# Will this change to a Trainium2 kernel pass its check?

The kernel runs 3 model parts in a row (sana, mpt1b, qwenmoe) on the 8 cores of one Trainium2 chip. It is written with Tile and Bass and kept as a source tree under src/, which a build step joins into one file. The check builds it, runs it in the instruction-level simulator with the race detector on, and compares the outputs with a reference. The source before the change passes.

## The change

~~~diff
--- a/src/common/matmul.py
+++ b/src/common/matmul.py
@@ -2,5 +2,6 @@
     end = len(lhs) - 1
     for t, l in enumerate(lhs):
         for out, w in outs:
-            kn.nc.tensor.matmul(out, lhsT=l, rhs=w[t], start=first and t == 0, stop=last and t == end)
+            one = kn.nc.tensor.matmul(out, lhsT=l, rhs=w[t], start=first and t == 0, stop=last and t == end)
+    return one
 
--- /dev/null
+++ b/src/common/order.py
@@ -0,0 +1,5 @@
+from concourse import mybir
+WAIT = mybir.DependencyInfo(mybir.DependencyClass.Sync, mybir.DependencyReason.DATA)
+def hold(kn, engine, event, reason):
+    kn.tc.add_manual_dep(engine.nop().ins, event.ins.name, WAIT, reason=reason)
+
--- a/src/common/stream.py
+++ b/src/common/stream.py
@@ -1,12 +1,13 @@
 from src.common.base import BF16, P
+from src.common.order import hold
 RING = 12
-DESCRIPTOR = 2048
+DESCRIPTOR = 1024
 def cut(src):
     run = 2 * src.shape[-1]
     return {"max_dma_last_dim": DESCRIPTOR} if run > DESCRIPTOR and run % DESCRIPTOR == 0 else {}
 class Stream:
     def __init__(self, kn):
-        self.tc, self.nc, self.turn = kn.tc, kn.nc, 0
+        self.kn, self.tc, self.nc, self.turn = kn, kn.tc, kn.nc, 0
         self.ring = [kn.tc.alloc_semaphore(f"stream{i}") for i in range(RING)]
     def load(self, pieces, queue=None):
         queue = queue or self.nc.sync
@@ -20,6 +21,8 @@
                 for sem, (_, loads) in zip(sems, group):
                     for dst, src in loads:
                         queue.dma_start(out=dst, in_=src, **cut(src)).then_inc(sem, 16)
+    def hold(self, event):
+        hold(self.kn, self.nc.sync, event, "loads keep clear of the exchange")
 class Weights:
     def __init__(self, kn, name, cuts, columns):
         self.cuts, self.tiles = list(zip(cuts, cuts[1:])), []
--- a/src/mpt1b/mlp.py
+++ b/src/mpt1b/mlp.py
@@ -8,7 +8,7 @@
     w, h, r = kn["mpt_up"], kn.tile("m_hid", [P, UP], BF16), kn["m_rstd", ("m_x2", s)][:]
     lhs = [kn["g1"][:, s, k, :] for k in range(KT)]
     for i, a in enumerate(halves):
-        accumulate(kn, lhs, [(a[:], [w[k][:, i * HALF : (i + 1) * HALF] for k in range(KT)])])
+        kn.kept["event", "m_up", s] = accumulate(kn, lhs, [(a[:], [w[k][:, i * HALF : (i + 1) * HALF] for k in range(KT)])])
         kn.nc.scalar.activation(out=h[:, i * HALF : (i + 1) * HALF], in_=a[:], func=ACTF.Gelu_apprx_tanh, scale=r)
     return h
 def turn_hidden(kn, s, h):
--- a/src/mpt1b/oproj.py
+++ b/src/mpt1b/oproj.py
@@ -7,7 +7,7 @@
 def project(kn, s):
     acc = kn.psum("acc", [P, COLS], F32)
     w = kn["mpt1b_o"]
-    accumulate(kn, [kn["g0"][:, s, k, :] for k in range(KT)], [(acc[:], [w[k] for k in range(KT)])])
+    kn.kept["event", "m_o", s] = accumulate(kn, [kn["g0"][:, s, k, :] for k in range(KT)], [(acc[:], [w[k] for k in range(KT)])])
     x2 = kn["m_x2"][:, s, :]
     kn.nc.vector.tensor_tensor(out=x2, in0=kn["x3"][:, s, 0:COLS], in1=acc[:], op=ALU.add)
     norm.send_stats(kn, ("m_x2", s), x2)
--- a/src/mpt1b/plan.py
+++ b/src/mpt1b/plan.py
@@ -3,7 +3,7 @@
     "mpt1b_q": ("r3", 0, 1), "mpt1b_k": ("r3", ROWS, 1), "mpt1b_v": ("r3", 2 * ROWS, 1), "mpt1b_o": ("r4", 0, 1),
     "mpt_up": ("r1", 0, 1), "mpt_down": ("r2", 0, 1),
     "m_qk": ("b", 0, 2), "m_v": ("b", 2048, 1), "m_kt": ("b", 3584, 1), "m_qt": ("b", 5120, 3), "m_p": ("b", 6656, 4), "m_pt": ("b", 9728, 2),
-    "m_hid": ("b", 0, 2), "m_hid_t": ("b", 4096, 2), "m_part": ("a", 0, 2),
+    "m_hid": ("b", 0, 2), "m_hid_t": ("b", 4096, 2), "m_part": ("r4", 0, 2),
     "m_x2": ("c", 0, 1), "y1": ("c", 4480, 3), "m_rows": ("c", 6720, 2), "m_cols": ("c", 7744, 5),
     "slope": ("con", 1952, 1), "slope_row": ("con", 1984, 1), "place": ("con", 2496, 1),
     "m_max": ("con", 3264, 4), "m_sum": ("con", 3392, 4), "m_rstd": ("con", 3520, 6), "gains": ("d", 1152, 1),
--- a/src/mpt1b/qkv.py
+++ b/src/mpt1b/qkv.py
@@ -9,7 +9,7 @@
     accs = [kn.psum("acc", [P, COLS], F32) for _ in range(3)]
     r = kn["m_rstd", ("x3", s)][:]
     weights = [[kn[f"mpt1b_{n}"][k] for k in range(KT)] for n in "qkv"]
-    accumulate(kn, [kn["g1"][:, s, k, :] for k in range(KT)], [(a[:], w) for a, w in zip(accs, weights)])
+    kn.kept["event", "m_qkv", s] = accumulate(kn, [kn["g1"][:, s, k, :] for k in range(KT)], [(a[:], w) for a, w in zip(accs, weights)])
     qk = kn.tile("m_qk", [P, 2 * COLS], BF16)
     kn.nc.vector.tensor_scalar(out=qk[:, 0:COLS], in0=accs[0][:], scalar1=r, scalar2=SCALE, op0=ALU.mult, op1=ALU.mult)
     kn.evac.scale(qk[:, COLS:], accs[1][:], r, "act")
--- a/src/qwenmoe/plan.py
+++ b/src/qwenmoe/plan.py
@@ -1,6 +1,6 @@
 ROWS = 16 * 256 * 2
 PLACES = {
-    "qwenmoe_q": ("r3", 0, 1), "qwenmoe_k": ("r3", ROWS, 1), "qwenmoe_v": ("r3", 2 * ROWS, 1), "q_wo": ("r4", 0, 1),
+    "qwenmoe_q": ("r3", 0, 1), "qwenmoe_k": ("r3", ROWS, 1), "qwenmoe_v": ("r3", 2 * ROWS, 1), "q_wo": ("r1", 0, 1),
     "key_t": ("kt", 0, 1), "k_raw": ("a", 0, 4), "values": ("x", 0, 1), "q_ht": ("st", 2112, 1),
     "q_bias": ("b", 8192, 1), "q_cos": ("d", 0, 1), "q_sin": ("d", 256, 1), "q_p": ("con", 1984, 1), "sum_tmp": ("con", 768, 1), "eye16": ("con", 768, 1),
 }
--- a/src/sana/plan.py
+++ b/src/sana/plan.py
@@ -7,6 +7,6 @@
     "sana_qt": ("b", 5120, 2), "state": ("b", 6656, 1), "key_sum": ("b", 7424, 1), "den": ("b", 7456, 2), "scaled": ("b", 7520, 1),
     "xn": ("c", 0, 2), "res": ("c", 0, 1), "x3": ("c", 4480, 1),
     "rows0": ("c", 6720, 1), "rows1": ("c", 7488, 1), "rows2": ("c", 8256, 1), "rows3": ("c", 9024, 1), "rows4": ("c", 9792, 1),
-    "sana_g_m": ("d", 0, 1), "sana_b_m": ("d", 576, 1), "x_own": ("r3", 0, 1), "b_o": ("r3", 2240, 1),
+    "sana_g_m": ("d", 0, 1), "sana_b_m": ("d", 576, 1), "x_own": ("kt", 0, 1), "b_o": ("kt", 2240, 1),
 }
 
--- a/src/schedule.py
+++ b/src/schedule.py
@@ -28,7 +28,6 @@
     load(loads.up(kn))
     for prepare in (state.prepare, down.prepare, keys.prepare, attend.prepare, kn.const.attention):
         prepare(kn)
-    load(keys.load(kn, i) for i in range(4))
     load(loads.down(kn))
     load(norms.gain_loads(kn) + attend.slope_loads(kn))
     load(mpt_loads.qkv(kn))
@@ -48,28 +47,18 @@
     mix.send_mix(kn, 2, mixes[2])
     mixes[3] = mix.mix(kn, 3, qkv.turn_queries(kn, qs[3]))
     mix.send_mix(kn, 3, mixes[3])
-    keys.turn(kn, 0, "act")
-    keys.turn(kn, 1, "dve")
-    keys.turn(kn, 2, "act")
-    keys.turn(kn, 3, "dve")
-    kn.stream.load(keys.load(kn, i) for i in range(4, 8))
-    kn.stream.load(mpt_loads.output(kn))
-    kn.stream.load(mpt_loads.up(kn))
     oproj.project_out(kn, 0)
     oproj.project_out(kn, 1)
     oproj.project_out(kn, 2)
     up.send_normal(kn, 0, up.second_norm(kn, 0))
     oproj.project_out(kn, 3)
     up.send_normal(kn, 1, up.second_norm(kn, 1))
-    keys.turn(kn, 4, "act")
     up.send_normal(kn, 2, up.second_norm(kn, 2))
-    keys.turn(kn, 5, "dve")
     up.send_normal(kn, 3, up.second_norm(kn, 3))
     hs = {0: up.up(kn, 0)}
     for s in range(1, 4):
         hs[s] = up.up(kn, s)
         up.send_hidden(kn, s - 1, hs[s - 1])
-    keys.turn(kn, 6, "act")
     up.send_hidden(kn, 3, hs[3])
     down.down(kn, 0)
     down.down(kn, 1)
@@ -77,17 +66,16 @@
     norms.send_normal(kn, "h1", 0, norms.first(kn, 0))
     down.down(kn, 3)
     norms.send_normal(kn, "h1", 1, norms.first(kn, 1))
-    keys.turn(kn, 7, "act")
     norms.send_normal(kn, "h1", 2, norms.first(kn, 2))
-    for s in range(4):
-        down.send_rows(kn, s)
-        down.store(kn, s)
 def mpt1b(kn):
     mpt_qkv.prepare(kn)
     mpt_oproj.prepare(kn)
     qk, ps = {}, {}
     qk[0] = mpt_qkv.project(kn, 0)
     attend.slope_rows(kn)
+    kn.stream.hold(kn["event", "m_qkv", 0])
+    kn.stream.load(mpt_loads.output(kn))
+    kn.stream.load(mpt_loads.up(kn))
     for s in range(3):
         if s < 2:
             qk[s + 1] = mpt_qkv.project(kn, s + 1)
@@ -96,18 +84,26 @@
         if s:
             attend.send_mix(kn, s - 1, ps[s - 1])
     attend.send_mix(kn, 2, ps[2])
+    for s in range(3):
+        mpt_oproj.project(kn, s)
+    for s in range(3):
+        norms.send_normal(kn, "m_h2", s, norms.second(kn, s))
+    hs = {0: mpt_mlp.up(kn, 0)}
+    kn.stream.hold(kn["event", "m_up", 0])
     kn.stream.load(mpt_loads.down(kn))
-    kn.stream.load(q_loads.values(kn))
+    kn.stream.load(keys.load(kn, i) for i in range(4))
+    hs[1] = mpt_mlp.up(kn, 1)
+    for s in range(4):
+        down.send_rows(kn, s)
+        down.store(kn, s)
+    mpt_mlp.turn_hidden(kn, 0, hs[0])
+    mpt_mlp.down(kn, 0)
+    for i, engine in enumerate(("act", "dve", "act", "dve")):
+        keys.turn(kn, i, engine)
+    kn.stream.load(keys.load(kn, i) for i in range(4, 8))
     kn.stream.load(q_loads.small(kn))
     kn.stream.load(q_loads.qkv(kn))
-    for s in range(3):
-        mpt_oproj.project(kn, s)
-    kn.stream.load(q_loads.output(kn))
-    for s in range(3):
-        norms.send_normal(kn, "m_h2", s, norms.second(kn, s))
-    hs = {0: mpt_mlp.up(kn, 0), 1: mpt_mlp.up(kn, 1)}
-    mpt_mlp.turn_hidden(kn, 0, hs[0])
-    mpt_mlp.down(kn, 0)
+    kn.stream.load(q_loads.values(kn))
     mpt_mlp.turn_hidden(kn, 1, hs[1])
     mpt_mlp.down(kn, 1)
     out.reduce(kn, 0)
@@ -116,10 +112,13 @@
     return hs[2]
 def last(kn, hidden):
     q_qkv.project(kn)
+    kn.stream.load(q_loads.output(kn))
     mpt_mlp.turn_hidden(kn, 2, hidden)
     q_qkv.rotate(kn)
     q_attend.new_score(kn)
     mpt_mlp.down(kn, 2)
+    for i, engine in enumerate(("act", "dve", "act", "dve")):
+        keys.turn(kn, 4 + i, engine)
     q_qkv.masked(kn)
     out.reduce(kn, 1)
     for s in range(2):
~~~

## Review

The change moves loads, moves placements, adds a manual dependency and halves the DMA descriptor. What order does src/schedule.py, from line 81 to line 141, set for the mpt1b and last stages?

~~~text
$ cat -n src/schedule.py | sed -n '81,141p'
81	    norms.send_normal(kn, "h1", 2, norms.first(kn, 2))
82	    for s in range(4):
83	        down.send_rows(kn, s)
84	        down.store(kn, s)
85	def mpt1b(kn):
86	    mpt_qkv.prepare(kn)
87	    mpt_oproj.prepare(kn)
88	    qk, ps = {}, {}
89	    qk[0] = mpt_qkv.project(kn, 0)
90	    attend.slope_rows(kn)
91	    for s in range(3):
92	        if s < 2:
93	            qk[s + 1] = mpt_qkv.project(kn, s + 1)
94	        mpt_qkv.turn_qk(kn, s, qk[s])
95	        ps[s] = [attend.scores(kn, s, h) for h in range(2)]
96	        if s:
97	            attend.send_mix(kn, s - 1, ps[s - 1])
98	    attend.send_mix(kn, 2, ps[2])
99	    kn.stream.load(mpt_loads.down(kn))
100	    kn.stream.load(q_loads.values(kn))
101	    kn.stream.load(q_loads.small(kn))
102	    kn.stream.load(q_loads.qkv(kn))
103	    for s in range(3):
104	        mpt_oproj.project(kn, s)
105	    kn.stream.load(q_loads.output(kn))
106	    for s in range(3):
107	        norms.send_normal(kn, "m_h2", s, norms.second(kn, s))
108	    hs = {0: mpt_mlp.up(kn, 0), 1: mpt_mlp.up(kn, 1)}
109	    mpt_mlp.turn_hidden(kn, 0, hs[0])
110	    mpt_mlp.down(kn, 0)
111	    mpt_mlp.turn_hidden(kn, 1, hs[1])
112	    mpt_mlp.down(kn, 1)
113	    out.reduce(kn, 0)
114	    q_norm.send_normal(kn)
115	    hs[2] = mpt_mlp.up(kn, 2)
116	    return hs[2]
117	def last(kn, hidden):
118	    q_qkv.project(kn)
119	    mpt_mlp.turn_hidden(kn, 2, hidden)
120	    q_qkv.rotate(kn)
121	    q_attend.new_score(kn)
122	    mpt_mlp.down(kn, 2)
123	    q_qkv.masked(kn)
124	    out.reduce(kn, 1)
125	    for s in range(2):
126	        out.send_rows(kn, s)
127	    scores = q_attend.scores(kn)
128	    q_attend.softmax(kn, scores)
129	    out.reduce(kn, 2)
130	    out.send_rows(kn, 2)
131	    q_attend.values(kn)
132	    q_oproj.project(kn)
133	    for s in range(3):
134	        out.store(kn, s)
135	    q_oproj.finish(kn)
136	def run(kn):
137	    with kn.tc.manual_schedule():
138	        head(kn)
139	        sana(kn)
140	        last(kn, mpt1b(kn))
141	        kn.ex.settle()
~~~

Lines 82 to 84 of src/schedule.py send down rows before mpt1b starts; the change moves that behind mpt_mlp.up, and moves the key turns and loads. How does src/common/exchange.py order remote writes, readers and counts?

~~~text
$ cat -n src/common/exchange.py | sed -n '1,27p'
1	from collections import deque
2	from src.common.base import GROUPS
3	DEPTH = 4
4	class Exchange:
5	    def __init__(self, kn, stack, sets, shared):
6	        self.cc = stack.enter_context(kn.tc.collective(replica_groups=GROUPS, sems=sets + DEPTH, shared_outs=shared))
7	        self.free, self.ring = list(self.cc.sems[DEPTH:]), deque(self.cc.sems[:DEPTH])
8	        self.sets, self.leaving = {}, deque()
9	        self.sent = kn.nc.gpsimd.remote_dma_broadcast_local_sem_inc
10	    def send(self, key, dst, src, pattern, sizes=None, spread="repeat"):
11	        one = self.sets.get(key)
12	        if one is None:
13	            self.settle(DEPTH - 1)
14	            one = self.sets[key] = {"landed": self.free.pop(0), "left": self.ring[0], "due": 0, "sources": []}
15	            self.ring.rotate(-1)
16	            self.leaving.append(one)
17	        one["due"] += self.cc.remote_dma_broadcast_einops(
18	            dst, src, remote_sem=one["landed"], local_sem=one["left"], sizes=sizes, **{spread: pattern}
19	        )
20	        one["sources"].append(src)
21	    def arrived(self, key, buffers):
22	        self.cc.wait_inc(self.sets[key]["landed"], self.sets[key]["due"], acquire=buffers)
23	    def settle(self, leave=0):
24	        while len(self.leaving) > leave:
25	            one = self.leaving.popleft()
26	            n = self.sent * len(one["sources"])
27	            self.cc.wait_inc(one["left"], n, acquire_for_writing=one["sources"], block_collective=True)
~~~

In the exchange, settle waits for left counts. Hazard A: shared bytes in kt, r1, r4. Who writes and reads key_t, k_raw, x_own, b_o, q_wo, mpt1b_o, mpt_up, m_part and values, in which files and lines?

~~~text
$ grep -rnE 'key_t|k_raw|x_own|b_o\b|q_wo|mpt1b_o|mpt_up|m_part|"values"|mpt_down' src
src/mpt1b/mlp.py:8:    w, h, r = kn["mpt_up"], kn.tile("m_hid", [P, UP], BF16), kn["m_rstd", ("m_x2", s)][:]
src/mpt1b/mlp.py:20:    w, ht = kn["mpt_down"], kn["m_hid_t", s]
src/mpt1b/mlp.py:23:    part = kn.tile("m_part", [P, D], BF16)
src/mpt1b/plan.py:3:    "mpt1b_q": ("r3", 0, 1), "mpt1b_k": ("r3", ROWS, 1), "mpt1b_v": ("r3", 2 * ROWS, 1), "mpt1b_o": ("r4", 0, 1),
src/mpt1b/plan.py:4:    "mpt_up": ("r1", 0, 1), "mpt_down": ("r2", 0, 1),
src/mpt1b/plan.py:6:    "m_hid": ("b", 0, 2), "m_hid_t": ("b", 4096, 2), "m_part": ("a", 0, 2),
src/mpt1b/loads.py:12:    return Weights(kn, "mpt1b_o", (0, 8, KT), COLS).pieces(lambda a, b, t: [(t[:], src[:, a:b, :])])
src/mpt1b/loads.py:15:    return Weights(kn, "mpt_up", range(0, KT + 1, step), UP).pieces(lambda a, b, t: [(t[:], w[:, a:b, :])])
src/mpt1b/loads.py:18:    return Weights(kn, "mpt_down", range(UP // P + 1), D).pieces(lambda a, b, t: [(t[:], src[:, a:b, :])])
src/mpt1b/oproj.py:9:    w = kn["mpt1b_o"]
src/qwenmoe/plan.py:3:    "qwenmoe_q": ("r3", 0, 1), "qwenmoe_k": ("r3", ROWS, 1), "qwenmoe_v": ("r3", 2 * ROWS, 1), "q_wo": ("r4", 0, 1),
src/qwenmoe/plan.py:4:    "key_t": ("kt", 0, 1), "k_raw": ("a", 0, 4), "values": ("x", 0, 1), "q_ht": ("st", 2112, 1),
src/qwenmoe/loads.py:11:    return Weights(kn, "q_wo", (0, 1, 2), D).pieces(lambda a, b, t: [(t[:], src[:, a:b, :])])
src/qwenmoe/loads.py:13:    t = kn.keep("values", [P, PAIRS, 2, E], BF16)
src/qwenmoe/attend.py:40:    acc, cache = kn.psum("aux", [P, HEADS, SEQS], F32), kn["values"]
src/qwenmoe/oproj.py:8:    part, w, mix = scratch.view(kn, "part"), kn["q_wo"], scratch.view(kn, "mix")
src/qwenmoe/keys.py:7:    kn.keep("key_t", [P, P, QUARTER], BF16)
src/qwenmoe/keys.py:9:    raw = kn.keep("k_raw", [P, STEP, E], BF16, slot=i)
src/qwenmoe/keys.py:13:    raw, ps = kn["k_raw", i], kn.psum("tp", [P, STEP, P], BF16)
src/qwenmoe/keys.py:16:    kn.evac.copy(kn["key_t"][:, :, i * STEP : (i + 1) * STEP], ps[:].rearrange("e j p -> e p j"), engine)
src/qwenmoe/keys.py:18:    return kn["key_t"][:, 4 * pair : 4 * pair + 4, :].rearrange("e q j -> e (q j)")
src/sana/plan.py:10:    "sana_g_m": ("d", 0, 1), "sana_b_m": ("d", 576, 1), "x_own": ("r3", 0, 1), "b_o": ("r3", 2240, 1),
src/sana/oproj.py:7:    x, b = kn.keep("x_own", [P, 4, COLS], BF16), kn.keep("b_o", [P, COLS], BF16)
src/sana/oproj.py:12:    return [(x, out), (b, spread_own(kn, b, kn.ins["sana_b_o"]))]
src/sana/oproj.py:15:    kn.nc.gpsimd.tensor_tensor(out=res[:], in0=kn["x_own"][:], in1=kn["b_o"][:].unsqueeze(1).to_broadcast([P, 4, COLS]), op=ALU.add)
~~~

Hazard A, in kt: src/qwenmoe/keys.py line 7 keeps key_t, and src/sana/oproj.py line 15 reads x_own and b_o, now also in kt. Which lines under docs describe tiles at fixed offsets that overlap, and a tile read after a later overlapping allocation?

~~~text
$ grep -rnE 'sbuf_pool|[Oo]verlap|tile_critical|manual_schedule|add_manual_dep|SbufPool' docs
(library or docs, not printed)
~~~

For hazard A, line 48 of the Tile page speaks of tiles placed by hand that overlap, so writes rather than allocation seem to set the order. What exactly do lines 28 to 66 say of the first write?

~~~text
$ cat -n docs/trainium-docs/programming-models/02-tile.md | sed -n '28,66p'
(library or docs, not printed)
~~~

The page showed that a first write waits for the last use of tiles written earlier on its bytes; key_t is first written in keys.turn, after src/sana/oproj.py line 15 reads x_own. Hazard B: the tenants of region c, where m_rows, m_cols and y1 of mpt1b are written. Who writes and reads these?

~~~text
$ grep -rnE 'rows[0-9{]|m_rows|m_cols|"y1"|x3|"cols"|ROWS|"res"|\("x"' src
src/mpt1b/plan.py:1:ROWS = 16 * 256 * 2
src/mpt1b/plan.py:3:    "mpt1b_q": ("r3", 0, 1), "mpt1b_k": ("r3", ROWS, 1), "mpt1b_v": ("r3", 2 * ROWS, 1), "mpt1b_o": ("r4", 0, 1),
src/mpt1b/plan.py:7:    "m_x2": ("c", 0, 1), "y1": ("c", 4480, 3), "m_rows": ("c", 6720, 2), "m_cols": ("c", 7744, 5),
src/mpt1b/attend.py:5:ROWS = 33
src/mpt1b/attend.py:7:    slope = kn.keep("slope", [ROWS, HEADS], BF16)
src/mpt1b/attend.py:11:    place = kn.keep("place", [ROWS, SLOTS, P], BF16)
src/mpt1b/attend.py:16:    row = kn.keep("slope_row", [ROWS, HEADS, P], BF16)
src/mpt1b/attend.py:17:    kn.nc.vector.tensor_copy(out=row[:], in_=kn["slope"][:].unsqueeze(2).to_broadcast([ROWS, HEADS, P]))
src/mpt1b/attend.py:38:    mix = kn.tile("m_cols", [P, HEADS, P], BF16)
src/mpt1b/qkv.py:10:    r = kn["m_rstd", ("x3", s)][:]
src/mpt1b/out.py:9:    y = kn.keep("y1", [P, COLS], BF16, slot=s)
src/mpt1b/out.py:14:    kn.ex.send(("y1", s), rows(kn, s), kn["y1", s][:], "R p c -> S p (R c)")
src/mpt1b/out.py:15:    kn.ex.arrived(("y1", s), [rows(kn, s)])
src/mpt1b/norms.py:10:    mv, h = norm.gathered(kn, (key, s)), kn.tile("m_rows", [P, COLS], BF16)
src/mpt1b/norms.py:16:    send(kn, (key, s), kn["g1"][:, s], turn(kn, h, "m_cols", 2, "act", ways=2), spread=16)
src/mpt1b/norms.py:18:    return center(kn, "x3", s, kn["x3"][:, s, 0:COLS], 0)
src/mpt1b/oproj.py:12:    kn.nc.vector.tensor_tensor(out=x2, in0=kn["x3"][:, s, 0:COLS], in1=acc[:], op=ALU.add)
src/main.py:24:            kn.kept["x", s] = kn.arena.tile("x", [P, 2240], BF16, part=s, at=4480 * s)
src/main.py:27:        kn.ex = Exchange(kn, stack, SETS, [kn[t][:] for t in ("g0", "g1", "stats", "q_ht", ("x", 0), ("x", 1), ("x", 2), ("x", 3))])
src/qwenmoe/norm.py:5:ROWS = 32
src/qwenmoe/norm.py:7:    y = kn["y1", 0]
src/qwenmoe/norm.py:9:    h = kn.tile("m_rows", [P, COLS], BF16)
src/qwenmoe/norm.py:10:    kn.nc.vector.tensor_tensor(out=h[0:ROWS, :], in0=y[0:ROWS, :], in1=kn["gains"][0:ROWS, 2, :], op=ALU.mult)
src/qwenmoe/norm.py:11:    ps = transpose.blocks(kn, h[0:ROWS, :], 2, rows=ROWS, ways=2)
src/qwenmoe/norm.py:12:    out = kn.tile("m_cols", [P, 2, SEQS], BF16)
src/qwenmoe/plan.py:1:ROWS = 16 * 256 * 2
src/qwenmoe/plan.py:3:    "qwenmoe_q": ("r3", 0, 1), "qwenmoe_k": ("r3", ROWS, 1), "qwenmoe_v": ("r3", 2 * ROWS, 1), "q_wo": ("r4", 0, 1),
src/qwenmoe/plan.py:4:    "key_t": ("kt", 0, 1), "k_raw": ("a", 0, 4), "values": ("x", 0, 1), "q_ht": ("st", 2112, 1),
src/sana/down.py:6:    kn.keep("x3", [P, 4, COLS], BF16)
src/sana/down.py:10:    x3 = kn["x3"][:, s, :]
src/sana/down.py:11:    kn.nc.vector.tensor_tensor(out=x3, in0=kn["res"][:, s, :], in1=acc[:], op=ALU.add)
src/sana/down.py:13:        norm.send_stats(kn, ("x3", s), x3[:, 0:256])
src/sana/down.py:15:    x, x3 = kn["x", s], kn["x3"][:, s, :]
src/sana/down.py:16:    kn.ex.send(("y0", s), x[:, 0:2048], x3[:, 0:256], "R p c -> S p (R c)")
src/sana/down.py:17:    kn.ex.send(("y0", s), x[:, 2048:], x3[:, 256:COLS], "R p c -> S p (R c)")
src/sana/mix.py:21:    send(kn, ("mix", s), kn["g0"][:, s], turn(kn, rows, "cols", 3, "act"), tail=E)
src/sana/plan.py:6:    "sana_k": ("b", 0, 1), "sana_v": ("b", 2304, 1), "cols": ("b", 0, 5),
src/sana/plan.py:8:    "xn": ("c", 0, 2), "res": ("c", 0, 1), "x3": ("c", 4480, 1),
src/sana/plan.py:9:    "rows0": ("c", 6720, 1), "rows1": ("c", 7488, 1), "rows2": ("c", 8256, 1), "rows3": ("c", 9024, 1), "rows4": ("c", 9792, 1),
src/sana/up.py:15:    dve, x2 = kn.nc.vector, kn["res"][:, s, :]
(45 lines in all)
~~~

Hazard B narrows: down.send_rows sends x3 slices, and y1 of mpt1b lies at c 4480 like x3, while settle leaves up to 3 keys unwaited. When does src/mpt1b/out.py write y1?

~~~text
$ cat -n src/mpt1b/out.py | sed -n '1,17p'
1	from src.common.base import ALU, BF16, F32, P
2	from src.common.stream import DESCRIPTOR
3	from src.mpt1b.config import COLS, D
4	from src.mpt1b.mlp import received
5	def reduce(kn, s):
6	    acc, got = kn.psum("aux", [P, COLS], F32), received(kn, s)
7	    for r in range(8):
8	        kn.nc.tensor.matmul(acc[:], lhsT=kn.const.ident[:], rhs=got[:, r, :], start=r == 0, stop=r == 7)
9	    y = kn.keep("y1", [P, COLS], BF16, slot=s)
10	    kn.nc.vector.tensor_tensor(out=y[:], in0=kn["m_x2"][:, s, :], in1=acc[:], op=ALU.add)
11	def rows(kn, s):
12	    return kn["g1"][:, s, 0:16, :].rearrange("p k t -> p (k t)")
13	def send_rows(kn, s):
14	    kn.ex.send(("y1", s), rows(kn, s), kn["y1", s][:], "R p c -> S p (R c)")
15	    kn.ex.arrived(("y1", s), [rows(kn, s)])
16	def store(kn, s):
17	    kn.nc.sync.dma_start(out=kn.outs[1][s * P : (s + 1) * P, :], in_=rows(kn, s), max_dma_last_dim=DESCRIPTOR)
~~~

For hazard B, src/mpt1b/out.py first writes y1 at line 10, in reduce. Which sends, tiles and engines does src/mpt1b/mlp.py use in up, turn_hidden and down, between the y0 sends and y1?

~~~text
$ cat -n src/mpt1b/mlp.py | sed -n '1,32p'
1	from src.common import transpose
2	from src.common.base import ACTF, BF16, F32, P
3	from src.common.matmul import accumulate
4	from src.mpt1b.config import COLS, D, KT, UP
5	HALF = 512
6	def up(kn, s):
7	    halves = [kn.psum("acc", [P, HALF], F32) for _ in range(2)]
8	    w, h, r = kn["mpt_up"], kn.tile("m_hid", [P, UP], BF16), kn["m_rstd", ("m_x2", s)][:]
9	    lhs = [kn["g1"][:, s, k, :] for k in range(KT)]
10	    for i, a in enumerate(halves):
11	        accumulate(kn, lhs, [(a[:], [w[k][:, i * HALF : (i + 1) * HALF] for k in range(KT)])])
12	        kn.nc.scalar.activation(out=h[:, i * HALF : (i + 1) * HALF], in_=a[:], func=ACTF.Gelu_apprx_tanh, scale=r)
13	    return h
14	def turn_hidden(kn, s, h):
15	    ps = transpose.blocks(kn, h, UP // P)
16	    ht = kn.keep("m_hid_t", [P, UP // P, P], BF16, slot=s)
17	    for i, e in enumerate(("dve", "act")):
18	        kn.evac.copy(ht[:, 4 * i : 4 * i + 4, :], ps[:, 4 * i : 4 * i + 4, :], e)
19	def down(kn, s):
20	    w, ht = kn["mpt_down"], kn["m_hid_t", s]
21	    if s == 2:
22	        kn.ex.settle(2)
23	    part = kn.tile("m_part", [P, D], BF16)
24	    for c in range(0, D, HALF):
25	        acc = kn.psum("acc", [P, HALF], F32)
26	        accumulate(kn, [ht[:, k, :] for k in range(UP // P)], [(acc[:], [w[k][:, c : c + HALF] for k in range(UP // P)])])
27	        kn.evac.copy(part[:, c : c + HALF], acc[:], ("dve", "act")[c // HALF % 2])
28	    got = received(kn, s)
29	    kn.ex.send(("part", s), got, part[:].rearrange("p (r c) -> p r c", c=COLS), "R p S c -> S p R c", spread="rearrange")
30	    kn.ex.arrived(("part", s), [got])
31	def received(kn, s):
32	    return kn["g0"][:, s, 0:16, :].rearrange("p (r c) t -> p r (c t)", c=2)
~~~

Between the y0 sends and y1 stand the sends of part 0 and part 1; each new key settles to 3, so y0 2 and y0 3, both reading tile x3, stay unsettled when reduce(0) first writes y1. Which send in src/qwenmoe/norm.py comes next and does it depend on y1?

~~~text
$ cat -n src/qwenmoe/norm.py | sed -n '1,20p'
1	from src.common import norm, transpose
2	from src.common.base import ALU, BF16, F32, P
3	from src.common.columns import send
4	from src.qwenmoe.config import COLS, EPS, SEQS, TOKENS
5	ROWS = 32
6	def send_normal(kn):
7	    y = kn["y1", 0]
8	    norm.send_stats(kn, ("q_x", 0), y[:], TOKENS)
9	    h = kn.tile("m_rows", [P, COLS], BF16)
10	    kn.nc.vector.tensor_tensor(out=h[0:ROWS, :], in0=y[0:ROWS, :], in1=kn["gains"][0:ROWS, 2, :], op=ALU.mult)
11	    ps = transpose.blocks(kn, h[0:ROWS, :], 2, rows=ROWS, ways=2)
12	    out = kn.tile("m_cols", [P, 2, SEQS], BF16)
13	    kn.evac.copy(out[:], ps[:, :, TOKENS], "dve")
14	    send(kn, ("q_h", 0), kn["q_ht"], out, spread=16)
15	def scale(kn):
16	    mv = norm.gathered(kn, ("q_x", 0), SEQS)
17	    mean, var, r = mv[0:SEQS, 0:1], mv[0:SEQS, 1:2], kn.tile("rstd", [P, 1], F32)
18	    kn.nc.vector.scalar_tensor_tensor(out=r[0:SEQS], in0=mean, scalar=mean, in1=var, op0=ALU.mult, op1=ALU.add)
19	    norm.rstd(kn, r[0:SEQS], r[0:SEQS], EPS)
20	    return r[0:SEQS]
~~~

src/qwenmoe/norm.py line 8 sends stats of y1 slot 0 right after out.reduce(0), and line 14 sends q_h. The settle of y0 2 and y0 3 would stand behind the first write of y1. Which docs lines speak of local_sem sends, their sources, tiles reused before the wait, or a deadlock from a wait traced too late?

~~~text
$ grep -rnE 'acquire_for_writing|local_sem=|Deadlock detected|last use' docs/trainium-docs/programming-models
(library or docs, not printed)
~~~

Whether acquire_for_writing counts as a use was not shown by the grep. Does send_stats in src/common/norm.py go through Exchange.send and so settle, from which source?

~~~text
$ cat -n src/common/norm.py | sed -n '1,17p'
1	from src.common.base import ALU, F32, P
2	def send_stats(kn, key, x, rows=slice(0, P)):
3	    st = kn.tile("stat_out", [P, 6], F32)
4	    kn.nc.vector.bn_stats(out=st[:], in_=x)
5	    n = len(range(P)[rows])
6	    dst = kn["stats"][0:n, kn.stat_slot(key)]
7	    kn.ex.send(key, dst, st[rows, :], "R p c -> S p R c")
8	    kn.ex.arrived(key, [dst])
9	def moments(kn, stats, n=P):
10	    mv = kn.tile("mean_var", [P, 2], F32)
11	    kn.nc.vector.bn_aggr(out=mv[0:n], in_=stats)
12	    return mv
13	def rstd(kn, out, var, eps):
14	    kn.nc.vector.tensor_scalar(out=out, in0=var, scalar1=eps, scalar2=None, op0=ALU.add)
15	    kn.nc.gpsimd.tensor_tensor(out=out, in0=out, in1=kn.const.half[0 : out.shape[0], :], op=ALU.pow)
16	def gathered(kn, key, n=P):
17	    return moments(kn, kn["stats"][0:n, kn.stat_slot(key)].rearrange("p r c -> p (r c)"), n)
~~~

Stats do go through Exchange.send at src/common/norm.py line 7, with stat_out as the source, so q_x settles to 3 before it is sent. The grep in docs pointed to line 206 of docs/trainium-docs/programming-models/02-tile.md on slots freed too late. What do lines 198 to 212 there say of manual schedule and the resulting stop?

~~~text
$ cat -n docs/trainium-docs/programming-models/02-tile.md | sed -n '198,212p'
(library or docs, not printed)
~~~

Line 206 of the Tile page says, of a manual schedule, that the build stops where the slot an instruction needs is freed only by something written after it on that same engine. It does not state outright that the wait counts as a use of the source tile. Does the check stop on the x3 and y1 cycle?

## Verdict

1. The change delays down.send_rows until after mpt_mlp.up(1). Its y0 sends read x3, placed at c 4480; y1 starts at the same offset.
2. Exchange.send settles to 3 before each new key. Before the change, mpt1b's mix and m_x2 sends likely drained y0 long before y1.
3. Now y0 0 to y0 3 are pending. part 0 pops y0 0, part 1 pops y0 1. Then out.reduce(0) first writes y1 (out.py line 10), with y0 2 and y0 3 unsettled.
4. Next, q_x (qwenmoe/norm.py line 8) pops y0 2 and sends statistics of y1. y0 3 is popped only behind that, likely at q_h, otherwise by settle(2) in mlp.py line 22.
5. A first write waits for the last use of the tile written earlier on its bytes. If the wait naming x3 is a use, which is likely but was not read outright, y1 waits for the y0 3 wait on Pool, behind the q_x send that needs y1: a cycle.
6. Closed by order: key_t is first written after src/sana/oproj.py line 15 reads x_own and b_o; m_part follows mpt1b_o's last project; q_wo is loaded after up(2) was traced; keys 4 to 7 load after turns 0 to 3.
7. Open, judged minor: the 1024-byte descriptors and region b under q_bias.

Forecast: deadlock.

## The check

~~~text
tile_stack_sana_mpt1b_qwenmoe.py: 48 modules, 1192 lines
E   concourse.bass_interp.DeadlockException: Deadlock detected!
E   Tile q_wo_0_2270 (needed by I-2731, InstRemoteWaitInc from src/common/stream.py:20) is waiting for a slot of tag 'q_wo_0' (without tag= or offset=, a tile's tag is its name) of pool 'arena' (bufs=1); live tiles on the bytes of that tag's free slots: mpt_up_0_1397.
E   Tile y1_2156 (needed by I-2157, InstTensorTensor from src/mpt1b/out.py:10) is waiting for a slot of tag 'y1' (without tag= or offset=, a tile's tag is its name) of pool 'arena' (bufs=3); live tiles on the bytes of that tag's free slots: x3_456.
E   If tiles on the same bytes must be live at the same time, give one of them other bytes, for example with offset= or a larger ring window.
Core 0 deadlocked waiting for tile slot q_wo_0_2270 (space=SB, bytes=524288, tag=Some("q_wo_0_arena_95")) in I-2731
Core 0 deadlocked waiting for tile slot y1_2156 (space=SB, bytes=65536, tag=Some("y1_arena_95")) in I-2157
(cores stuck: [0]; every core's waits and its program are in check.log)
1 failed
~~~

## Finding the cause

The check stopped in Tile's scheduler: y1_2156, first written at src/mpt1b/out.py line 10, waits for x3_456, and q_wo_0 waits for mpt_up_0. Which further lines of check.log name slots, users of x3_456 or instructions that never started?

~~~text
$ grep -rnE 'x3_456|y1_2156|mpt_up_0_1397|RemoteWaitInc|waiting|I-2157' check.log
2:Core 0, ins I-2159, InstBNStats from src/common/norm.py:4 deadlocked waiting for instruction I-2157, InstTensorTensor from src/mpt1b/out.py:10 to complete in instruction I-2159
3:Core 0, ins I-2161, InstRemoteDMABroadcastHostgenTriggerAnt from src/common/exchange.py:17 deadlocked waiting for instruction I-2159, InstBNStats from src/common/norm.py:4 to complete in instruction I-2161
4:Core 0, ins I-2162, InstRemoteWaitInc from src/common/exchange.py:22 deadlocked waiting for instruction I-2161, InstRemoteDMABroadcastHostgenTriggerAnt from src/common/exchange.py:17 to complete in instruction I-2162
5:Core 0, ins I-2164, InstTensorTensor from src/qwenmoe/norm.py:10 deadlocked waiting for instruction I-2157, InstTensorTensor from src/mpt1b/out.py:10 to complete in instruction I-2164
6:Core 0, ins I-2164, InstTensorTensor from src/qwenmoe/norm.py:10 deadlocked waiting for instruction I-2159, InstBNStats from src/common/norm.py:4 to start in instruction I-2164
7:Core 0, ins I-2166, InstMatmult from src/common/transpose.py:10 deadlocked waiting for instruction I-2164, InstTensorTensor from src/qwenmoe/norm.py:10 to complete in instruction I-2166
8:Core 0, ins I-2167, InstMatmult from src/common/transpose.py:10 deadlocked waiting for instruction I-2164, InstTensorTensor from src/qwenmoe/norm.py:10 to complete in instruction I-2167
9:Core 0, ins I-2167, InstMatmult from src/common/transpose.py:10 deadlocked waiting for instruction I-2166, InstMatmult from src/common/transpose.py:10 to start in instruction I-2167
10:Core 0, ins I-2169, InstTensorCopy from src/common/evac.py:14 deadlocked waiting for instruction I-2167, InstMatmult from src/common/transpose.py:10 to complete in instruction I-2169
11:Core 0, ins I-2169, InstTensorCopy from src/common/evac.py:14 deadlocked waiting for instruction I-2166, InstMatmult from src/common/transpose.py:10 to complete in instruction I-2169
12:Core 0, ins I-2169, InstTensorCopy from src/common/evac.py:14 deadlocked waiting for instruction I-2164, InstTensorTensor from src/qwenmoe/norm.py:10 to start in instruction I-2169
13:Core 0, ins I-2170, InstRemoteWaitInc from src/common/exchange.py:27 deadlocked waiting for instruction I-2162, InstRemoteWaitInc from src/common/exchange.py:22 to start in instruction I-2170
14:Core 0, ins I-2171, InstRemoteDMABroadcastHostgenTriggerAnt from src/common/exchange.py:17 deadlocked waiting for instruction I-2169, InstTensorCopy from src/common/evac.py:14 to complete in instruction I-2171
15:Core 0, ins I-2171, InstRemoteDMABroadcastHostgenTriggerAnt from src/common/exchange.py:17 deadlocked waiting for instruction I-2170, InstRemoteWaitInc from src/common/exchange.py:27 to start in instruction I-2171
16:Core 0, ins I-2172, InstRemoteWaitInc from src/common/exchange.py:22 deadlocked waiting for instruction I-2171, InstRemoteDMABroadcastHostgenTriggerAnt from src/common/exchange.py:17 to complete in instruction I-2172
[cut]
~~~

Which calls of settle, send and arrived stand in src/ now, so that the sends between the y0 sends and y1 can be counted completely?

~~~text
$ grep -rnE 'settle\(|ex\.send\(|\.arrived\(|send_\w+\(kn|[^_.a-z]send\(kn|DEPTH' src
src/mpt1b/mlp.py:22:        kn.ex.settle(2)
src/mpt1b/mlp.py:29:    kn.ex.send(("part", s), got, part[:].rearrange("p (r c) -> p r c", c=COLS), "R p S c -> S p R c", spread="rearrange")
src/mpt1b/mlp.py:30:    kn.ex.arrived(("part", s), [got])
src/mpt1b/attend.py:34:def send_mix(kn, s, ps):
src/mpt1b/attend.py:40:    send(kn, ("m_mix", s), kn["g0"][:, s], mix)
src/mpt1b/out.py:13:def send_rows(kn, s):
src/mpt1b/out.py:14:    kn.ex.send(("y1", s), rows(kn, s), kn["y1", s][:], "R p c -> S p (R c)")
src/mpt1b/out.py:15:    kn.ex.arrived(("y1", s), [rows(kn, s)])
src/mpt1b/norms.py:15:def send_normal(kn, key, s, h):
src/mpt1b/norms.py:16:    send(kn, (key, s), kn["g1"][:, s], turn(kn, h, "m_cols", 2, "act", ways=2), spread=16)
src/mpt1b/oproj.py:13:    norm.send_stats(kn, ("m_x2", s), x2)
src/qwenmoe/norm.py:6:def send_normal(kn):
src/qwenmoe/norm.py:8:    norm.send_stats(kn, ("q_x", 0), y[:], TOKENS)
src/qwenmoe/norm.py:14:    send(kn, ("q_h", 0), kn["q_ht"], out, spread=16)
src/qwenmoe/oproj.py:14:    kn.ex.send(("y2", 0), got, part, "R p c -> S (R p) c")
src/qwenmoe/oproj.py:15:    kn.ex.arrived(("y2", 0), [got])
src/sana/down.py:13:        norm.send_stats(kn, ("x3", s), x3[:, 0:256])
src/sana/down.py:14:def send_rows(kn, s):
src/sana/down.py:16:    kn.ex.send(("y0", s), x[:, 0:2048], x3[:, 0:256], "R p c -> S p (R c)")
src/sana/down.py:17:    kn.ex.send(("y0", s), x[:, 2048:], x3[:, 256:COLS], "R p c -> S p (R c)")
src/sana/down.py:18:    kn.ex.arrived(("y0", s), [x[:]])
src/sana/mix.py:20:def send_mix(kn, s, rows):
src/sana/mix.py:21:    send(kn, ("mix", s), kn["g0"][:, s], turn(kn, rows, "cols", 3, "act"), tail=E)
src/sana/up.py:22:def send_normal(kn, s, h):
src/sana/up.py:23:    send(kn, ("h2", s), kn["g1"][:, s], turn(kn, h, "cols", 3, "act", ways=2), tail=TAIL, spread=16)
src/sana/up.py:29:def send_hidden(kn, s, h):
src/sana/up.py:30:    send(kn, ("hid", s), kn["g0"][:, s], turn(kn, h[:, 0:COLS], "cols", 4, "dve", ways=4), spread=HID_P // 8)
src/sana/oproj.py:20:    norm.send_stats(kn, ("x2", s), x2)
src/schedule.py:45:            mix.send_mix(kn, s - 2, mixes[s - 2])
src/schedule.py:47:    mix.send_mix(kn, 2, mixes[2])
src/schedule.py:49:    mix.send_mix(kn, 3, mixes[3])
src/schedule.py:53:    up.send_normal(kn, 0, up.second_norm(kn, 0))
src/schedule.py:55:    up.send_normal(kn, 1, up.second_norm(kn, 1))
src/schedule.py:56:    up.send_normal(kn, 2, up.second_norm(kn, 2))
src/schedule.py:57:    up.send_normal(kn, 3, up.second_norm(kn, 3))
src/schedule.py:61:        up.send_hidden(kn, s - 1, hs[s - 1])
src/schedule.py:62:    up.send_hidden(kn, 3, hs[3])
src/schedule.py:66:    norms.send_normal(kn, "h1", 0, norms.first(kn, 0))
src/schedule.py:68:    norms.send_normal(kn, "h1", 1, norms.first(kn, 1))
src/schedule.py:69:    norms.send_normal(kn, "h1", 2, norms.first(kn, 2))
(61 lines in all)
~~~

Where does src/qwenmoe/scratch.py lay its views, and could any of them touch y1?

~~~text
$ cat -n src/qwenmoe/scratch.py | sed -n '1,22p'
1	from src.common.base import BF16, F32
2	SIZE = {F32: 4, BF16: 2}
3	VIEWS = {
4	    "q": ("g1", 0, (16, 2, 128), BF16), "v": ("g1", 512, (16, 256), BF16), "masked": ("g1", 1024, (128, 2, 16, 16), BF16),
5	    "pt": ("g1", 2048, (128, 4, 16), BF16), "mix": ("g1", 2176, (128, 2, 16), BF16), "diag": ("g1", 2240, (16, 2, 16), BF16),
6	    "small": ("g1", 2304, (16, 6, 2), F32), "cross": ("g1", 2560, (16, 4, 128), F32),
7	    "qk": ("g0", 0, (16, 4, 128), F32), "turned": ("g0", 2048, (16, 4, 128), F32),
8	    "part": ("g0", 0, (16, 2048), BF16), "rows": ("g1", 0, (16, 2048), BF16),
9	}
10	def view(kn, name):
11	    buf, at, shape, dtype = VIEWS[name]
12	    flat = kn[buf][0 : shape[0], 3, :, :].rearrange("p k t -> p (k t)")
13	    if dtype == F32:
14	        flat = flat.bitcast(F32)
15	    n = 1
16	    for d in shape[1:]:
17	        n *= d
18	    at //= SIZE[dtype]
19	    flat = flat[:, at : at + n]
20	    if len(shape) == 3:
21	        return flat.rearrange("p (a b) -> p a b", a=shape[1])
22	    return flat.rearrange("p (a b c) -> p a b c", a=shape[1], b=shape[2]) if len(shape) == 4 else flat
~~~

src/qwenmoe/scratch.py places its views in g0 and g1, so they do not touch y1. check.log lines 2 to 4, 13 and 15 show y1, its statistics, the q_x send and arrival, and a settle wait I-2170 queued behind that arrival. Does settling to 2 ahead of out.reduce(0) free x3 in time?

The check names y1_2156, written at src/mpt1b/out.py line 10, waiting for x3_456. The change moved down.send_rows from the end of sana to behind mpt_mlp.up(1), so y0 0 to y0 3, whose sources are x3 slices, are followed by part 0 and part 1 before out.reduce(0). Exchange.send settles to 3: part 0 pops y0 0, part 1 pops y0 1, and y0 2 and y0 3 stay unsettled. q_x pops y0 2, q_h pops y0 3. check.log lines 2 to 4 and 13 show the cycle: the statistics wait for y1, the q_x send for the statistics, its arrival for the send, and settle wait I-2170 stands behind that arrival. That wait names x3 and y1 needs x3 released. q_wo_0 likely waits as a consequence, since mpt_up serves the blocked up(2).

~~~diff
--- a/src/schedule.py
+++ b/src/schedule.py
@@ -106,6 +106,7 @@
     kn.stream.load(q_loads.values(kn))
     mpt_mlp.turn_hidden(kn, 1, hs[1])
     mpt_mlp.down(kn, 1)
+    kn.ex.settle(2)
     out.reduce(kn, 0)
     q_norm.send_normal(kn)
     hs[2] = mpt_mlp.up(kn, 2)
~~~

The y0 sends are settled before y1 is first written, leaving part 0 and part 1 pending, so x3 is released and the build likely completes. The settle at src/mpt1b/mlp.py line 22 still covers part 0. The run likely passes.

~~~text
tile_stack_sana_mpt1b_qwenmoe.py: 48 modules, 1193 lines
Relative error of output 0 in the simulator: 2.700e-03
Relative error of output 1 in the simulator: 4.006e-03
Relative error of output 2 in the simulator: 4.901e-03
1 passed
~~~

## Why

The change moved down.send_rows behind mpt_mlp.up(1), leaving y0 2 and y0 3, whose sources are slices of x3, unsettled when out.reduce(0) first writes y1 on x3's bytes. The build stopped with y1 waiting for x3. In check.log, settle wait I-2170 (src/common/exchange.py line 27), by the count of pops the one for y0 3, stood behind the arrival of the q_x send, whose statistics needed y1. With kn.ex.settle(2) before out.reduce(0) the check passed, and the q_wo_0 message was gone too. The patch settles y0 2 and y0 3 together, so the runs do not separate them.

In these versions the build stopped where a settle wait for a send from x3 was traced behind a send that needed y1, and the check passed where all y0 settles preceded y1's first write.

Read before the verdict: src/schedule.py:81-141, src/common/exchange.py:1-27, docs/trainium-docs/programming-models/02-tile.md:28-66, src/mpt1b/out.py:1-17, src/mpt1b/mlp.py:1-32, src/qwenmoe/norm.py:1-20, src/common/norm.py:1-17, docs/trainium-docs/programming-models/02-tile.md:198-212.
